# Will this change to a Trainium2 kernel pass its check?

The kernel runs 3 model parts in a row (internvit, dcn, santa) on the 8 cores of one Trainium2 chip. It is written with Tile and Bass and kept as a source tree under src/, which a build step joins into one file. The check builds it, runs it in the instruction-level simulator with the race detector on, and compares the outputs with a reference. The source before the change passes.

## The change

~~~diff
--- a/src/common/norms.py
+++ b/src/common/norms.py
@@ -1,4 +1,4 @@
-from src.common.kinds import ACT, ALU, repeat
+from src.common.kinds import ACT, ALU
 from src.common.tables import LN_EXP
 def row_stats(nc, stats, x, parts, mv=None, width=512):
     for j in parts:
@@ -12,35 +12,4 @@
     nc.scalar.activation(out, scratch, ACT.Exp, scale=-0.5)
 def center_scale(nc, out, x, mean, inv):
     nc.vector.tensor_scalar(out, x, mean, inv, ALU.subtract, ALU.mult)
-class ColumnNorm:
-    def __init__(self, env, x, ps, inv, center, square, eps, group=8):
-        self.env, self.nc, self.x, self.ps, self.inv, self.eps = env, env.nc, x, ps, inv, eps
-        self.center, self.square = center, square
-        self.chunks = x.shape[1]
-        self.groups = [slice(g, g + group) for g in range(0, self.chunks, group)]
-        self.weights = env.consts.mean[self.chunks * 128][:]
-    def _mean(self, i, x, chunks):
-        for c in range(chunks.start, chunks.stop):
-            last = self.nc.tensor.matmul(self.ps[:, i, :], self.weights, x[:, c, :], start=c == 0, stop=c == self.chunks - 1)
-        return last
-    def mean(self):
-        return [self._mean(0, self.x, g) for g in self.groups][-1]
-    def squares(self, engine="act"):
-        for g in self.groups:
-            mean, c, sq = repeat(self.ps[:, 0, :], 1, g.stop - g.start), self.center[:, g, :], self.square[:, g, :]
-            self.nc.vector.tensor_sub(c, self.x[:, g, :], mean)
-            if engine == "act":
-                self.nc.scalar.activation(sq, c, ACT.Square)
-            else:
-                self.nc.vector.tensor_mul(sq, c, c)
-    def variance(self):
-        for g in self.groups:
-            self._mean(1, self.square, g)
-        rstd(self.env, self.inv[:, 0, :], self.ps[:, 1, :], self.eps, self.inv[:, 1, :])
-    def gain(self, gain):
-        for g in self.groups:
-            self.nc.vector.tensor_mul(self.center[:, g, :], self.center[:, g, :], gain[:, g, :])
-    def scale(self, out, tokens=slice(None)):
-        inv = repeat(self.inv[:, 0, tokens], 1, self.chunks)
-        self.nc.vector.tensor_mul(out, self.center[:, :, tokens], inv)
 
--- a/src/common/rows.py
+++ b/src/common/rows.py
@@ -5,12 +5,12 @@
 def blocks(n):
     return [slice(i, min(i + 32, n)) for i in range(0, n, 32)]
 class Far:
-    def __init__(self, name, rows, width, start=0):
-        self.name, self.rows, self.width, self.start, self.tensor = name, rows, width, start, None
+    def __init__(self, name, rows, width, start=0, gap=0):
+        self.name, self.rows, self.width, self.start, self.gap, self.tensor = name, rows, width, start, gap, None
     def __call__(self, env):
         if self.tensor is None:
-            self.tensor = env.nc.dram_tensor(f"{self.name}_far", [self.rows, self.width], BF16)
-        return self.tensor[:, :]
+            self.tensor = env.nc.dram_tensor(f"{self.name}_far", [self.rows, self.width + self.gap], BF16)
+        return self.tensor[:, : self.width]
     def store(self, env, out):
         env.nc.sync.dma_start(out=out[self.start : self.start + self.rows, :], in_=self(env))
 class FarRows:
--- /dev/null
+++ b/src/common/spread.py
@@ -0,0 +1,7 @@
+def split(env, parts, rows):
+    env.nc.vector.tensor_copy(parts[:, 0], rows)
+    env.nc.vector.tensor_sub(parts[:, 1], rows, parts[:, 0])
+def spread(env, out, parts):
+    for i, part in enumerate(parts):
+        env.nc.tensor.matmul(out, env.consts.ones[:], part, start=i == 0, stop=i == 1)
+
--- a/src/internvit/back.py
+++ b/src/internvit/back.py
@@ -1,5 +1,4 @@
 from src.common import warm
-from src.common.tables import LN_EXP
 from src.internvit import finish, mlp
 from src.internvit.front import Project
 def send_part(env, half):
@@ -7,24 +6,35 @@
 def first_half(env):
     banks = env.banks.ids("iv_mlp")
     second, up = Project(env, 1, env.banks.ring("iv_second")), mlp.Up(env, 0, banks)
-    up.multiply(0, range(0, 4))
+    up.multiply(0)
+    up.multiply(1)
+    up.spread(banks[4:6])
+    for m in (0, 1):
+        up.norm(m)
+    up.multiply(2)
+    up.multiply(3)
     second.project(0)
     second.project(1)
-    up.multiply(0, range(4, 8))
-    second.center()
-    up.multiply(1, range(0, 5))
+    for m in (2, 3):
+        up.norm(m)
     second.send()
-    up.multiply(1, range(5, 8))
-    for m in range(4):
-        if m > 1:
-            up.multiply(m)
-        up.gelu(m)
-    mlp.down(env, 0, banks[5:] + banks[:5])
+    env.stream.enter("iv_down0", depth=8, after=["iv_xgall1"], upto="sa_wup_7")
+    mlp.down(env, 0, banks[5:] + banks[:5], range(0, 4))
+    second.mean()
+    mlp.down(env, 0, banks[:4], range(4, 8))
     send_part(env, 0)
+    second.variance()
+    second.keep()
 def second_half(env):
     banks = env.banks.ids("iv_mlp")
-    mlp.up(env, 1, banks[1:])
-    env.tables.use(LN_EXP)
+    up = mlp.Up(env, 1, banks[1:])
+    up.multiply(0)
+    up.multiply(1)
+    up.spread((banks[5], banks[0]))
+    up.multiply(2)
+    up.multiply(3)
+    for m in range(4):
+        up.norm(m)
     finish.scale(env, 0, finish.total(env, 0, env.banks.ring("iv_small")))
     env.exchange.gather(env.sb["dcn_xT"][:], env.sb["iv_yT0"][:], "R p c t -> S p R c t")
     mlp.down(env, 1, banks)
--- a/src/internvit/finish.py
+++ b/src/internvit/finish.py
@@ -8,5 +8,5 @@
     accumulate(env.nc, ps[:].rearrange("p c t -> p (c t)"), pairs)
     return ps
 def scale(env, half, ps):
-    add_scaled(env, "internvit_ls_m", ps, env.sb[f"iv_xbb{half}"], env.sb[f"iv_yT{half}"], range(CHUNKS))
+    add_scaled(env, env.vectors.cols("internvit_ls_m"), ps, env.sb[f"iv_xbb{half}"], env.sb[f"iv_yT{half}"], range(CHUNKS))
 
--- a/src/internvit/fold.py
+++ b/src/internvit/fold.py
@@ -1,11 +1,15 @@
+from src.common.kinds import ALU
 from src.common.matmul import accumulate
 from src.internvit.config import CHUNKS
-def bias_column(env):
-    env.nc.vector.tensor_copy(env.sb["iv_bm"][:], env.vectors.cols("internvit_b_m"))
-def bias(env, ring):
-    nc, sb, vec = env.nc, env.sb, env.vectors
-    ps = ring.next([128, 4])
+def columns(env):
+    for i, name in enumerate(("g_m", "b_m")):
+        env.nc.vector.tensor_copy(env.sb["iv_gb"][:, :, i], env.vectors.cols(f"internvit_{name}"))
+def coefficients(env, ring):
+    nc, coef = env.nc, env.sb["iv_coef"]
+    ps = ring.next([128, 4, 2])
     for m in range(4):
-        accumulate(nc, ps[:, m : m + 1], [(env.stream.chunk("iv_wup", c)[:, m * 128 : (m + 1) * 128], sb["iv_bm"][:, c : c + 1]) for c in range(CHUNKS)])
-    nc.vector.tensor_add(sb["iv_bup"][:], ps[:], vec.cols("internvit_b_up"))
+        cols = slice(m * 128, (m + 1) * 128)
+        accumulate(nc, ps[:, m, :], [(env.stream.chunk("iv_wup", c)[:, cols], env.sb["iv_gb"][:, c, :]) for c in range(CHUNKS)])
+    nc.vector.tensor_scalar(coef[:, :, 0], ps[:, :, 0], -1.0, None, ALU.mult)
+    nc.vector.tensor_add(coef[:, :, 1], ps[:, :, 1], env.vectors.cols("internvit_b_up"))
 
--- a/src/internvit/front.py
+++ b/src/internvit/front.py
@@ -7,14 +7,17 @@
     def project(self, part):
         self.ps.append(self.ring.next([128, 4, 64]))
         proj.project(self.env, self.half, self.ps[part], part)
-    def center(self):
-        self.norm = proj.Norm(self.env, self.half, self.ring)
-        self.norm.center()
     def send(self):
-        self.norm.scale()
         sb, half = self.env.sb, self.half
-        self.env.exchange.gather(sb[f"iv_h2all{half}"][:], sb[f"iv_h2{half}"][:], "R p c t -> S p R c t")
-        proj.keep(self.env, half, self.ps)
+        self.env.exchange.gather(sb[f"iv_xgall{half}"][:], sb[f"iv_xg{half}"][:], "R p c t -> S p R c t")
+        proj.keep(self.env, half, self.ps, "xb", "x1")
+    def mean(self):
+        self.statistics = proj.Statistics(self.env, self.half, self.ring)
+        self.statistics.mean()
+    def variance(self):
+        self.statistics.variance()
+    def keep(self):
+        proj.keep(self.env, self.half, self.ps, "xbb", "xbb")
 def vectors(env, ring):
     for page in (0, 1):
         env.vectors.turn(page, ring)
@@ -64,21 +67,24 @@
     sb = env.sb
     env.exchange.scatter(sb[f"iv_mixr{half}"][:], sb["iv_mixT"][:, half])
     if half == 0:
-        env.stream.enter("iv_attend0", depth=8, after=["iv_mixr0"], upto="dcn_wd3_7")
+        env.stream.enter("iv_attend0", depth=8, after=["iv_mixr0"], upto="dcn_wd3_2")
     else:
-        env.stream.enter("iv_up0", depth=8, after=["iv_h2all0", "iv_mixr1"], upto="sa_wup_7")
+        env.stream.enter("iv_up0", depth=8, after=["iv_mixr1"], upto="sa_wup_4")
+def send_first(env, first):
+    first.send()
+    env.stream.enter("iv_attend0", depth=8, after=["iv_xgall0"], upto="dcn_wd3_5")
 def attention(env, units, steps, folds):
     first = Project(env, 0, units)
     steps |= {
         6: [lambda: vectors(env, units)],
-        7: [lambda: proj.scaled_biases(env), lambda: fold.bias_column(env)],
+        7: [lambda: proj.scaled_biases(env), lambda: fold.columns(env)],
         17: [lambda: send_mix(env, 0)],
         20: [lambda: proj.residual(env, 0, units)],
         22: [lambda: first.project(0)],
-        23: [lambda: first.project(1)],
-        25: [first.center],
-        27: [first.send],
-        28: [lambda: proj.residual(env, 1, units)],
+        23: [lambda: first.project(1), lambda: send_first(env, first)],
+        25: [first.mean],
+        27: [first.variance],
+        28: [first.keep, lambda: proj.residual(env, 1, units)],
     }
     for k in range(TICKS):
         units.tick(k)
@@ -86,9 +92,7 @@
             step()
     units.finish()
     send_mix(env, 1)
-    warm.keep(env, env.banks.ids("iv_warm")[0], 6, env.sb["iv_mixT"][:, 0])
-    fold.bias(env, units)
-    warm.keep(env, env.banks.ids("iv_warm")[0], 13, env.sb["iv_mixT"][:, 0])
+    fold.coefficients(env, units)
     for step in folds:
         step()
 
--- a/src/internvit/mlp.py
+++ b/src/internvit/mlp.py
@@ -1,5 +1,8 @@
 from src.common import evac
+from src.common.kinds import ALU
+from src.common.matmul import accumulate
 from src.common.pipeline import Group
+from src.common.spread import spread
 from src.internvit.config import CHUNKS
 ALL = slice(None)
 def weights(env, name):
@@ -8,30 +11,30 @@
     def __init__(self, env, half, banks):
         self.env, self.half = env, half
         self.ps = [env.banks.take(b, [128, 512]) for b in banks[:4]]
-    def multiply(self, m, chunks=range(CHUNKS)):
-        h2 = self.env.sb[f"iv_h2all{self.half}"]
-        for c in chunks:
-            lhsT = self.env.stream.chunk("iv_wup", c)[:, m * 128 : (m + 1) * 128]
-            self.env.nc.tensor.matmul(self.ps[m][:], lhsT, h2[:, :, c, :], start=c == 0, stop=c == CHUNKS - 1)
-    def gelu(self, m):
-        evac.gelu(self.env, self.env.sb[f"iv_hid{self.half}_{m}"][:], self.ps[m][:], self.env.sb["iv_bup"][:, m : m + 1])
-def up(env, half, banks):
-    sb = env.sb
-    h2, groups = sb[f"iv_h2all{half}"], []
-    for m in range(4):
-        pairs = [(env.stream.chunk("iv_wup", c)[:, m * 128 : (m + 1) * 128], h2[:, :, c, :]) for c in range(CHUNKS)]
-        out, bias = sb[f"iv_hid{half}_{m}"][:], sb["iv_bup"][:, m : m + 1]
-        groups.append(Group([128, 512], [(ALL, pairs)], "act", lambda ps, out=out, bias=bias: evac.gelu(env, out, ps, bias), out))
-    env.pipeline.run(f"iv_up{half}", groups, banks, weights(env, "iv_wup") + [h2[:]], [sb["iv_bup"][:]])
-def down(env, half, banks):
+    def multiply(self, m):
+        xg = self.env.sb[f"iv_xgall{self.half}"]
+        cols = slice(m * 128, (m + 1) * 128)
+        accumulate(self.env.nc, self.ps[m][:], [(self.env.stream.chunk("iv_wup", c)[:, cols], xg[:, :, c, :]) for c in range(CHUNKS)])
+    def spread(self, banks):
+        env = self.env
+        for k, (name, bank) in enumerate(zip(("iv_mean", "iv_inv_m"), banks)):
+            ps = env.banks.take(bank, [128, 8, 64])
+            spread(env, ps[:], [env.sb[f"iv_stats{self.half}"][:, :, i, k, :] for i in (0, 1)])
+            env.nc.scalar.copy(env.sb[name][:], ps[:].rearrange("p r t -> p (r t)"))
+    def norm(self, m):
+        sb, pre = self.env.sb, self.env.sb[f"iv_pre{m % 2}"][:]
+        self.env.nc.vector.scalar_tensor_tensor(pre, sb["iv_mean"][:], sb["iv_coef"][:, m, 0:1], self.ps[m][:], ALU.mult, ALU.add)
+        self.env.nc.vector.tensor_mul(pre, pre, sb["iv_inv_m"][:])
+        evac.gelu(self.env, sb[f"iv_hid{self.half}_{m}"][:], pre, sb["iv_coef"][:, m, 1:2])
+def down(env, half, banks, chunks=range(CHUNKS)):
     nc, sb = env.nc, env.sb
     part, groups = sb[f"iv_part{half}"], []
     hid = [sb[f"iv_hid{half}_{k}"][:] for k in range(4)]
-    for n in range(CHUNKS):
+    for n in chunks:
         pairs = [(env.stream.chunk("iv_wdown", k)[:, n * 128 : (n + 1) * 128], hid[k]) for k in range(4)]
         engine, out = "act" if n % 2 else "dve", part[:, :, n, :]
         def empty(ps, engine=engine, out=out):
             return evac.copy(nc, engine, out, ps.rearrange("p (s t) -> p s t", t=64))
         groups.append(Group([128, 512], [(ALL, pairs)], engine, empty, part[:]))
-    env.pipeline.run(f"iv_down{half}", groups, banks, weights(env, "iv_wdown") + hid)
+    env.pipeline.run(f"iv_down{half}_{chunks.start}", groups, banks, weights(env, "iv_wdown") + hid)
 
--- a/src/internvit/plan.py
+++ b/src/internvit/plan.py
@@ -34,8 +34,13 @@
         Buf("iv_own", [64, 2, 1024], BF16, "load", "iv_proj0"),
         Buf("iv_lsb_a", [128, 8], F32, "load", "iv_proj1"),
         Buf("iv_lsb_m", [128, 8], F32, "load", "iv_proj1"),
-        Buf("iv_bm", [128, 8], BF16, "iv_attend0", "iv_proj1"),
-        Buf("iv_bup", [128, 4], F32, "iv_norm", "iv_up1"),
+        Buf("iv_lsg", [128, 8], F32, "load", "iv_up0"),
+        Buf("iv_gb", [128, 8, 2], BF16, "iv_attend0", "iv_proj1"),
+        Buf("iv_coef", [128, 4, 2], F32, "iv_proj0", "iv_up1"),
+        Buf("iv_mean", [128, 512], F32, "iv_up0", "iv_up1"),
+        Buf("iv_inv_m", [128, 512], F32, "iv_up0", "iv_up1"),
+        Buf("iv_pre0", [128, 512], F32, "iv_up0", "iv_up1"),
+        Buf("iv_pre1", [128, 512], F32, "iv_up0", "iv_up1"),
     ]
     out += [Buf("iv_inv", [128, 2, 512], F32, "iv_attend0", "iv_proj0")]
     out += [Buf(f"iv_pt{i}", [128, 512], BF16, "iv_values", "iv_proj0") for i in range(4)]
@@ -52,12 +57,15 @@
     out += halves("iv_mixr", [128, 8, 64], BF16, ("iv_values", "iv_values"), ("iv_proj0", "iv_up0"))
     out += halves("iv_xb", [128, 8, 64], F32, ("iv_attend0", "iv_attend0"), normed)
     out += halves("iv_xbb", [128, 8, 64], F32, ("iv_attend0", "iv_attend0"), ("iv_finish0", "dcn_first"))
+    out += halves("iv_xbg", [128, 8, 64], F32, ("iv_attend0", "iv_attend0"), ("iv_proj0", "iv_up0"))
     out += halves("iv_x1", [128, 8, 64], BF16, proj, normed)
     out += halves("iv_c", [128, 8, 64], BF16, proj, normed)
     out += halves("iv_sq", [128, 8, 64], BF16, proj, normed)
-    out += halves("iv_inv_m", [128, 2, 64], F32, proj, normed)
-    out += halves("iv_h2", [128, 8, 64], BF16, proj, down)
-    out += halves("iv_h2all", [128, 8, 8, 64], BF16, ("iv_values", "iv_proj1"), up)
+    out += halves("iv_row", [1, 3, 64], F32, proj, normed)
+    out += halves("iv_parts", [1, 2, 2, 64], BF16, proj, down)
+    out += halves("iv_stats", [1, 8, 2, 2, 64], BF16, ("iv_values", "iv_proj1"), up)
+    out += halves("iv_xg", [128, 8, 64], BF16, proj, down)
+    out += halves("iv_xgall", [128, 8, 8, 64], BF16, ("iv_values", "iv_proj1"), up)
     for m in range(4):
         out += [Buf(f"iv_hid{b}_{m}", [128, 512], BF16, up[b], down[b]) for b in (0, 1)]
     out += halves("iv_part", [128, 8, 8, 64], BF16, down, ("iv_up1", "dcn_deep2"))
--- a/src/internvit/proj.py
+++ b/src/internvit/proj.py
@@ -1,6 +1,7 @@
 from src.common.kinds import ALU, BF16, repeat
 from src.common.matmul import accumulate
-from src.common.norms import ColumnNorm
+from src.common.norms import rstd
+from src.common.spread import split
 from src.common.tokens import OWN
 from src.common.transpose import turn
 from src.internvit.config import CHUNKS, EPS
@@ -8,36 +9,46 @@
     nc, sb, vec = env.nc, env.sb, env.vectors
     nc.vector.tensor_mul(sb["iv_lsb_a"][:], vec.cols("internvit_ls_a"), vec.cols("internvit_b_o"))
     nc.vector.tensor_mul(sb["iv_lsb_m"][:], vec.cols("internvit_ls_m"), vec.cols("internvit_b_down"))
+    nc.vector.tensor_mul(sb["iv_lsg"][:], vec.cols("internvit_ls_a"), vec.cols("internvit_g_m"))
 def residual(env, half, ring):
     nc, sb = env.nc, env.sb
     ps = ring.next([128, CHUNKS, OWN], BF16)
     for c in range(CHUNKS):
         turn(env, ps[:, c, :], sb["iv_own"][:, half, c * 128 : (c + 1) * 128])
-    nc.vector.tensor_add(sb[f"iv_xb{half}"][:], ps[:], repeat(sb["iv_lsb_a"][:], 2, OWN))
-    nc.vector.tensor_add(sb[f"iv_xbb{half}"][:], sb[f"iv_xb{half}"][:], repeat(sb["iv_lsb_m"][:], 2, OWN))
+    xb = sb[f"iv_xb{half}"][:]
+    nc.vector.tensor_add(xb, ps[:], repeat(sb["iv_lsb_a"][:], 2, OWN))
+    nc.vector.tensor_mul(sb[f"iv_xbg{half}"][:], xb, env.vectors.spread("internvit_g_m", OWN))
+    nc.vector.tensor_add(sb[f"iv_xbb{half}"][:], xb, repeat(sb["iv_lsb_m"][:], 2, OWN))
 def project(env, half, ps, part):
     chunks = range(part * CHUNKS // 2, (part + 1) * CHUNKS // 2)
     for m in chunks:
         pairs = [(env.stream.chunk("iv_wo", r)[:, m * 128 : (m + 1) * 128], env.sb[f"iv_mixr{half}"][:, r, :]) for r in range(8)]
         accumulate(env.nc, ps[:, m - chunks.start, :], pairs)
-    add_scaled(env, "internvit_ls_a", ps, env.sb[f"iv_xb{half}"], env.sb[f"iv_x1{half}"], chunks)
-def keep(env, half, parts):
-    xbb, n = env.sb[f"iv_xbb{half}"], CHUNKS // 2
+    add_scaled(env, env.sb["iv_lsg"][:], ps, env.sb[f"iv_xbg{half}"], env.sb[f"iv_xg{half}"], chunks)
+def keep(env, half, parts, x, out):
+    n = CHUNKS // 2
     for i, ps in enumerate(parts):
-        add_scaled(env, "internvit_ls_a", ps, xbb, xbb, range(i * n, (i + 1) * n))
+        add_scaled(env, env.vectors.cols("internvit_ls_a"), ps, env.sb[f"iv_{x}{half}"], env.sb[f"iv_{out}{half}"], range(i * n, (i + 1) * n))
 def add_scaled(env, gain, ps, x, out, chunks):
     for i, m in enumerate(chunks):
-        env.nc.vector.scalar_tensor_tensor(out[:, m, :], ps[:, i, :], env.vectors.col(gain, m), x[:, m, :], ALU.mult, ALU.add)
-class Norm:
+        env.nc.vector.scalar_tensor_tensor(out[:, m, :], ps[:, i, :], gain[:, m : m + 1], x[:, m, :], ALU.mult, ALU.add)
+class Statistics:
     def __init__(self, env, half, ring):
-        x1, c, sq, inv, self.h2 = (env.sb[f"iv_{n}{half}"][:] for n in ("x1", "c", "sq", "inv_m", "h2"))
-        self.columns = ColumnNorm(env, x1, ring.next([128, 2, OWN]), inv, c, sq, EPS)
-        self.gain = env.vectors.spread("internvit_g_m", OWN)
-    def center(self):
-        self.columns.mean()
-        self.columns.squares("dve")
-    def scale(self):
-        self.columns.variance()
-        self.columns.gain(self.gain)
-        self.columns.scale(self.h2)
+        self.env, self.half, self.ps = env, half, ring.next([128, 2, OWN])
+        self.x1, self.c, self.sq, self.row, self.parts = (env.sb[f"iv_{n}{half}"][:] for n in ("x1", "c", "sq", "row", "parts"))
+        self.weights = env.consts.mean[CHUNKS * 128][:]
+    def _mean(self, i, x):
+        for c in range(CHUNKS):
+            self.env.nc.tensor.matmul(self.ps[:, i, :], self.weights, x[:, c, :], start=c == 0, stop=c == CHUNKS - 1)
+    def mean(self):
+        self._mean(0, self.x1)
+        self.env.nc.vector.tensor_sub(self.c, self.x1, repeat(self.ps[:, 0, :], 1, CHUNKS))
+        self.env.nc.vector.tensor_mul(self.sq, self.c, self.c)
+    def variance(self):
+        env, sb, half = self.env, self.env.sb, self.half
+        self._mean(1, self.sq)
+        env.nc.scalar.copy(self.row[:, 0], self.ps[0:1, 0, :])
+        rstd(env, self.row[:, 1], self.ps[0:1, 1, :], EPS, self.row[:, 2])
+        split(env, self.parts, self.row[:, 0:2])
+        env.exchange.gather(sb[f"iv_stats{half}"][:], self.parts, "R p i k t -> S p R i k t")
 
--- a/src/results.py
+++ b/src/results.py
@@ -3,7 +3,7 @@
 from src.common.rows import Far, FarRows, PairedRows
 from src.common.tokens import CUTS
 from src.santa.config import PAIR
-FAR = {"y0_1": Far("y0_1", 512, 1024, 512), "y1": Far("y1", 512, 2048), "y2": Far("y2", 192, 2048)}
+FAR = {"y0_1": Far("y0_1", 512, 1024, 512), "y1": Far("y1", 512, 2048, gap=32), "y2": Far("y2", 192, 2048)}
 Y0 = (PairedRows("y0_0", 1024), FarRows(FAR["y0_1"], 1024, CUTS[1]))
 Y1 = FarRows(FAR["y1"], 1024, CUTS[0], rows=128, split=True)
 Y2 = [FarRows(FAR["y2"], 512, [(0, PAIR, 0)], rows=PAIR, split=True, part=i, parts=2, at=64 * i) for i in (0, 1)]
--- a/src/santa/norm.py
+++ b/src/santa/norm.py
@@ -1,5 +1,6 @@
 from src.common import halves
 from src.common.kinds import repeat
+from src.common.spread import split, spread
 from src.dcn.norm import sides
 from src.santa.config import EPS, HALF, MINE, OWN, PAIR
 def tokens(env, chunks=slice(None)):
@@ -38,14 +39,10 @@
     def combine(self):
         mine, other = (self.sb["sa_statsr"][:, h::2].rearrange("p q k t -> p k q t") for h in (0, 1))
         halves.combine(self.env, self.rows[:, 0], self.rows[:, 1], self.sb["sa_scratch"][:], mine, other, EPS)
-        high, low = self.parts[:, 0], self.parts[:, 1]
-        self.nc.vector.tensor_copy(high, self.rows[:])
-        self.nc.vector.tensor_sub(low, self.rows[:], high)
+        split(self.env, self.parts[:], self.rows[:])
     def spread(self, ring):
         ps = ring.next([128, 2, 4, PAIR])
-        for i in (0, 1):
-            rhs = self.parts[:, i].rearrange("p k q t -> p (k q t)")
-            self.nc.tensor.matmul(ps[:].rearrange("p k q t -> p (k q t)"), self.env.consts.ones[:], rhs, start=i == 0, stop=i == 1)
+        spread(self.env, ps[:].rearrange("p k q t -> p (k q t)"), [self.parts[:, i].rearrange("p k q t -> p (k q t)") for i in (0, 1)])
         self.nc.vector.tensor_copy(self.sb["sa_inv"][:], ps[:, 0])
         self.nc.vector.tensor_copy(self.sb["sa_total"][:], ps[:, 1])
 
--- a/src/schedule.py
+++ b/src/schedule.py
@@ -52,10 +52,10 @@
 def layers(env):
     sb, meet = env.sb, env.exchange.open
     units, steps = front.keys_and_values(env)
-    with meet([sb[n][:] for n in ("iv_mixr0", "iv_mixr1", "iv_h2all0")], 3, "first"):
+    with meet([sb[n][:] for n in ("iv_mixr0", "iv_xgall0", "iv_stats0", "iv_mixr1")], 4, "first"):
         folds = [lambda: dcn_first.fold(env, "dcn_wd1"), lambda: dcn_first.fold(env, "dcn_wc0"), lambda: dcn_first.bias_plus_one(env)]
         front.attention(env, units, steps, folds)
-    with meet([sb[n][:] for n in ("iv_h2all1", "iv_recv0")], 2, "second"):
+    with meet([sb[n][:] for n in ("iv_xgall1", "iv_stats1", "iv_recv0")], 3, "second"):
         back.first_half(env)
     with meet([sb[n][:] for n in ("dcn_xT", "iv_recv1", "dcn_hid1r", "dcn_x1r")], 4, "third"):
         back.second_half(env)
~~~

## Review

The diff replaces the gathered normed tile iv_h2all by iv_xgall and iv_stats, and src/schedule.py raises the meet counts to 4 and 3. Starting from that hunk: how does layers open the exchange, and in which order do the phases run?

~~~text
$ cat -n src/schedule.py | sed -n '1,80p'
1	from contextlib import ExitStack
2	from src import results
3	from src.common import consts, vectors
4	from src.common.arena import Arena
5	from src.common.banks import Banks
6	from src.common.env import Env
7	from src.common.kinds import ENG, PSUM
8	from src.common.tables import LN_EXP
9	from src.dcn import config as dcn_config
10	from src.dcn import first as dcn_first
11	from src.dcn import flow as dcn_flow
12	from src.dcn import plan as dcn_plan
13	from src.dcn import weights as dcn_weights
14	from src.internvit import back, front, qkv
15	from src.internvit import config as iv_config
16	from src.internvit import plan as iv_plan
17	from src.internvit import weights as iv_weights
18	from src.santa import config as sa_config
19	from src.santa import flow as sa_flow
20	from src.santa import plan as sa_plan
21	from src.santa import weights as sa_weights
22	STAGES = ["load", "iv_norm", "iv_values", "iv_attend0", "iv_proj0", "iv_proj1", "iv_up0", "iv_down0"]
23	STAGES += ["iv_up1", "iv_finish0", "iv_down1", "dcn_first", "dcn_deep2", "dcn_cross1", "dcn_deep3", "dcn_join"]
24	STAGES += ["sa_norm", "sa_up", "sa_down", "sa_finish"]
25	def run(tc, ins, outs):
26	    with ExitStack() as stack:
27	        pool = stack.enter_context(tc.tile_pool(name="arena", bufs=1))
28	        psum = stack.enter_context(tc.tile_pool(name="banks", bufs=1, space=PSUM))
29	        weights = iv_weights.weights(ins) + dcn_weights.weights(ins) + sa_weights.weights(ins)
30	        bufs = consts.buffers(STAGES[0], STAGES[-1]) + vectors.buffers(STAGES[0], STAGES[-1])
31	        bufs += iv_plan.buffers() + dcn_plan.buffers() + sa_plan.buffers() + results.buffers()
32	        bufs += [b for w in weights for b in w.buffers()]
33	        env = Env(tc, ins, outs, Arena(pool, STAGES, bufs), Banks(psum, iv_plan.BANKS, dcn_plan.BANKS, sa_plan.BANKS))
34	        env.stream.add(iv_weights.first_loads(ins), weights)
35	        stack.enter_context(tc.manual_schedule(engines={ENG.PE, ENG.Activation, ENG.DVE, ENG.Pool, ENG.SP}))
36	        setup(env)
37	        layers(env)
38	def setup(env):
39	    env.tables.use(LN_EXP)
40	    env.rank.on(env.nc.scalar)
41	    env.stream.enter("load", depth=8, upto="dcn_wc1_15")
42	    iv_weights.early_vectors(env)
43	    qkv.prepare(env)
44	    for page, prefix, names in (
45	        (0, "internvit", iv_config.VECTORS),
46	        (0, "dcn", dcn_config.VECTORS),
47	        (1, "dcn", dcn_config.MORE_VECTORS),
48	        (1, "santa", sa_config.VECTORS),
49	    ):
50	        for v in names:
51	            env.vectors.load(page, f"{prefix}_{v}", env.ins[f"{prefix}_{v}"][:], env.nc.gpsimd)
52	def layers(env):
53	    sb, meet = env.sb, env.exchange.open
54	    units, steps = front.keys_and_values(env)
55	    with meet([sb[n][:] for n in ("iv_mixr0", "iv_mixr1", "iv_h2all0")], 3, "first"):
56	        folds = [lambda: dcn_first.fold(env, "dcn_wd1"), lambda: dcn_first.fold(env, "dcn_wc0"), lambda: dcn_first.bias_plus_one(env)]
57	        front.attention(env, units, steps, folds)
58	    with meet([sb[n][:] for n in ("iv_h2all1", "iv_recv0")], 2, "second"):
59	        back.first_half(env)
60	    with meet([sb[n][:] for n in ("dcn_xT", "iv_recv1", "dcn_hid1r", "dcn_x1r")], 4, "third"):
61	        back.second_half(env)
62	        y0 = dcn_flow.columns(env)
63	    env.order.mark("third left", env.exchange.left)
64	    with meet([sb[n][:] for n in ("dcn_hid2s", "dcn_statsr", "sa_hall", "sa_statsr")] + [results.FAR["y0_1"](env)], 5, "fourth"):
65	        spread = sa_flow.tokens(env, y0, *dcn_flow.tokens(env))
66	    with meet([sb[n][:] for n in ("sa_recv0", "sa_recv1")] + [results.FAR[n](env) for n in ("y1", "y2")], 5, "fifth"):
67	        sa_flow.perceptron(env, spread)
~~~

Lines 22-24 of src/schedule.py list the stages and line 33 hands them with the Buf lists to Arena from src/common/arena.py; lines 55-67 gave the meet counts but not placement. The new Buf lifetimes in plan.py depend on it. How does Arena pack tiles, check liveness and guard reuse of a range?

~~~text
$ cat -n src/common/arena.py | sed -n '1,80p'
1	import random
2	from src.common.kinds import size_of
3	ALIGN = 64
4	SMALL = 2048
5	PROLOGUE = 3
6	LIMIT = 207 * 1024
7	class Buf:
8	    def __init__(self, name, shape, dtype, first, last, need=None, early=None):
9	        self.name, self.shape, self.dtype, self.first, self.last = name, list(shape), dtype, first, last
10	        self.need, self.early = need, early
11	    def bytes(self):
12	        n = size_of(self.dtype)
13	        for d in self.shape[1:]:
14	            n *= d
15	        return -(-n // ALIGN) * ALIGN
16	class Plan:
17	    def __init__(self, bufs, stages, seed):
18	        self.at = {s: i for i, s in enumerate(stages)}
19	        self.stages = stages
20	        self.placed, self.offset, self.born = [], {}, {}
21	        fixed, rng = [b for b in bufs if b.first is not None], random.Random(seed)
22	        rng.shuffle(fixed)
23	        weight = {b.name: b.bytes() * rng.uniform(1, 8) for b in fixed}
24	        fixed.sort(key=lambda b: (self.at[b.last] < PROLOGUE, -weight[b.name]))
25	        fits = all(self.put(b, self.at[b.first]) for b in fixed)
26	        born, self.lateness = 0, 0 if fits else float("inf")
27	        for b in bufs if fits else ():
28	            if b.first is None:
29	                tries = range(max(born, self.at[b.early]), self.at[b.need] + 1)
30	                born = next((s for s in tries if self.put(b, s)), len(stages))
31	                self.lateness += born * b.bytes() if born < len(stages) else float("inf")
32	    def put(self, b, born):
33	        last, n = self.at[b.last], b.bytes()
34	        assert born <= last, b.name
35	        busy = sorted((o, o + m) for o, m, lo, hi in self.placed if lo <= last and born <= hi)
36	        gaps, end = [], 0
37	        for o, e in busy + [(LIMIT, LIMIT)]:
38	            if o - end >= n:
39	                gaps.append((end, o))
40	            end = max(end, e)
41	        if not gaps:
42	            return False
43	        small = n < SMALL and b.first is not None
44	        spot = gaps[-1][1] - n if small else gaps[0][0] if b.first is None else min(gaps, key=lambda g: g[1] - g[0])[0]
45	        self.placed.append((spot, n, born, last))
46	        self.offset[b.name], self.born[b.name] = spot, self.stages[born]
47	        return True
48	def best_plan(bufs, stages, tries=200):
49	    plan = min((Plan(bufs, stages, seed) for seed in range(tries)), key=lambda p: p.lateness)
50	    assert plan.lateness < float("inf"), "arena: no plan fits"
51	    return plan
52	class Arena:
53	    def __init__(self, pool, stages, bufs):
54	        self.pool = pool
55	        self.bufs = {b.name: b for b in bufs}
56	        assert len(self.bufs) == len(bufs), "two buffers of one name"
57	        self.plan = best_plan(bufs, stages)
58	        self.tiles = {}
59	    def __getitem__(self, name):
60	        if name not in self.tiles:
61	            b = self.bufs[name]
62	            self.tiles[name] = self.pool.tile(b.shape, b.dtype, name=name, tag=name, offset=self.plan.offset[name])
63	        return self.tiles[name]
~~~

src/common/arena.py lines 32-46 answered placement: ranges may be shared where stage intervals are disjoint, and lines 59-62 create a tile at first use, without checking the stage. Hazard one: second.mean, variance and keep now run inside the iv_down0 part of first_half. Which last stages do proj, normed, up and down give in plan.py?

~~~text
$ cat -n src/internvit/plan.py | sed -n '1,80p'
1	from src.common.arena import Buf
2	from src.common.kinds import BF16, F32
3	BANKS = {
4	    "iv_warm": (0,),
5	    "iv_turned": (4, 5, 6, 7),
6	    "iv_qkv": (2, 3),
7	    "iv_early_scores": (0, 1),
8	    "iv_scores": (0, 1, 2, 3),
9	    "iv_shifted": (4, 5),
10	    "iv_mixed": (6, 7),
11	    "iv_mlp": (0, 1, 2, 3, 4, 5),
12	    "iv_small": (6, 7),
13	    "iv_second": (6, 7, 4),
14	    "y0_0": (6, 4, 0, 1),
15	    "y0_1": (7,),
16	}
17	def halves(name, shape, dtype, first, last):
18	    return [Buf(f"{name}{b}", shape, dtype, first[b], last[b]) for b in (0, 1)]
19	def buffers():
20	    out = [
21	        Buf("iv_h", [128, 4, 1024], BF16, "iv_norm", "iv_norm"),
22	        Buf("iv_stats", [128, 8, 2, 6], F32, "iv_norm", "iv_norm"),
23	        Buf("iv_mv", [128, 8, 2], F32, "iv_norm", "iv_norm"),
24	        Buf("iv_rstd", [128, 8, 2], F32, "iv_norm", "iv_norm"),
25	        Buf("iv_hT", [128, 8, 1024], BF16, "iv_norm", "iv_values"),
26	        Buf("iv_wq", [128, 8, 128], BF16, "load", "iv_norm"),
27	        Buf("iv_wk", [128, 8, 128], BF16, "load", "iv_norm"),
28	        Buf("iv_wv", [128, 8, 128], BF16, "load", "iv_values"),
29	        Buf("iv_rows", [128, 128], BF16, "load", "iv_values"),
30	        Buf("iv_early_raw", [128, 16], BF16, "load", "iv_norm"),
31	        Buf("iv_early", [128, 16], F32, "load", "iv_norm"),
32	        Buf("iv_v", [128, 8, 256], BF16, "load", "iv_proj0"),
33	        Buf("iv_mixT", [128, 2, 8, 64], BF16, "iv_attend0", "iv_down0"),
34	        Buf("iv_own", [64, 2, 1024], BF16, "load", "iv_proj0"),
35	        Buf("iv_lsb_a", [128, 8], F32, "load", "iv_proj1"),
36	        Buf("iv_lsb_m", [128, 8], F32, "load", "iv_proj1"),
37	        Buf("iv_bm", [128, 8], BF16, "iv_attend0", "iv_proj1"),
38	        Buf("iv_bup", [128, 4], F32, "iv_norm", "iv_up1"),
39	    ]
40	    out += [Buf("iv_inv", [128, 2, 512], F32, "iv_attend0", "iv_proj0")]
41	    out += [Buf(f"iv_pt{i}", [128, 512], BF16, "iv_values", "iv_proj0") for i in range(4)]
42	    out += [Buf(f"iv_tops{u}", [128, 4, 2], F32, "load", "iv_proj0") for u in range(4)]
43	    out += [Buf(f"iv_x{t}", [128, 1024], BF16, "load", "iv_norm") for t in range(8)]
44	    for h in (0, 1):
45	        out += [
46	            Buf(f"iv_q{h}", [128, 1024], BF16, "load", "iv_proj0"),
47	            Buf(f"iv_k{h}", [128, 1024], BF16, "load", "iv_proj0"),
48	            Buf(f"iv_max{h}", [128, 4, 65], BF16, "load", "iv_proj0"),
49	        ]
50	    proj, up, down, finish = (("iv_proj0", "iv_proj1"), ("iv_up0", "iv_up1"), ("iv_down0", "iv_down1"), ("iv_finish0", "dcn_first"))
51	    normed = ("iv_proj0", "iv_down0")
52	    out += halves("iv_mixr", [128, 8, 64], BF16, ("iv_values", "iv_values"), ("iv_proj0", "iv_up0"))
53	    out += halves("iv_xb", [128, 8, 64], F32, ("iv_attend0", "iv_attend0"), normed)
54	    out += halves("iv_xbb", [128, 8, 64], F32, ("iv_attend0", "iv_attend0"), ("iv_finish0", "dcn_first"))
55	    out += halves("iv_x1", [128, 8, 64], BF16, proj, normed)
56	    out += halves("iv_c", [128, 8, 64], BF16, proj, normed)
57	    out += halves("iv_sq", [128, 8, 64], BF16, proj, normed)
58	    out += halves("iv_inv_m", [128, 2, 64], F32, proj, normed)
59	    out += halves("iv_h2", [128, 8, 64], BF16, proj, down)
60	    out += halves("iv_h2all", [128, 8, 8, 64], BF16, ("iv_values", "iv_proj1"), up)
61	    for m in range(4):
62	        out += [Buf(f"iv_hid{b}_{m}", [128, 512], BF16, up[b], down[b]) for b in (0, 1)]
63	    out += halves("iv_part", [128, 8, 8, 64], BF16, down, ("iv_up1", "dcn_deep2"))
64	    out += halves("iv_recv", [128, 8, 512], BF16, ("iv_proj1", "iv_up1"), finish)
65	    out += [Buf("iv_yT0", [128, 8, 64], BF16, "iv_finish0", "dcn_deep2"), Buf("iv_yT1", [128, 8, 64], BF16, "dcn_first", "dcn_cross1")]
66	    return out
~~~

plan.py line 51 ends normed for half 1 at iv_down0, so hazard one is closed for x1, c, sq, xb and row. Still open: the weight loads that stream.enter issues under changed upto and after, meet counts 4 and 3, the stats gather, banks and tables. Where are enter, open, gather and rstd defined, and in which files?

~~~text
$ grep -rnE 'def (enter|chunk|open|gather|scatter|rstd|use|take|ring|ids|next|left|gelu|project|cols|spread|turn|run|keep|send_part)\b|upto|after=|stream\.' src
src/internvit/proj.py:18:def project(env, half, ps, part):
src/internvit/proj.py:21:        pairs = [(env.stream.chunk("iv_wo", r)[:, m * 128 : (m + 1) * 128], env.sb[f"iv_mixr{half}"][:, r, :]) for r in range(8)]
src/internvit/proj.py:24:def keep(env, half, parts):
src/internvit/norm_in.py:44:    def turn(self, tiles=range(4)):
src/internvit/norm_in.py:48:    def spread(self):
src/internvit/mlp.py:14:            lhsT = self.env.stream.chunk("iv_wup", c)[:, m * 128 : (m + 1) * 128]
src/internvit/mlp.py:16:    def gelu(self, m):
src/internvit/mlp.py:22:        pairs = [(env.stream.chunk("iv_wup", c)[:, m * 128 : (m + 1) * 128], h2[:, :, c, :]) for c in range(CHUNKS)]
src/internvit/mlp.py:31:        pairs = [(env.stream.chunk("iv_wdown", k)[:, n * 128 : (n + 1) * 128], hid[k]) for k in range(4)]
src/internvit/front.py:7:    def project(self, part):
src/internvit/front.py:67:        env.stream.enter("iv_attend0", depth=8, after=["iv_mixr0"], upto="dcn_wd3_7")
src/internvit/front.py:69:        env.stream.enter("iv_up0", depth=8, after=["iv_h2all0", "iv_mixr1"], upto="sa_wup_7")
src/internvit/fold.py:9:        accumulate(nc, ps[:, m : m + 1], [(env.stream.chunk("iv_wup", c)[:, m * 128 : (m + 1) * 128], sb["iv_bm"][:, c : c + 1]) for c in range(CHUNKS)])
src/internvit/scores.py:57:    def next(self, shape, dtype=F32):
src/internvit/back.py:5:def send_part(env, half):
src/schedule.py:25:def run(tc, ins, outs):
src/schedule.py:34:        env.stream.add(iv_weights.first_loads(ins), weights)
src/schedule.py:41:    env.stream.enter("load", depth=8, upto="dcn_wc1_15")
src/dcn/first.py:23:    first = accumulate(nc, ps[:], [(env.stream.chunk(weight, c)[:, m * 128 : (m + 1) * 128], sb["dcn_xT"][:, :, c, :]) for c in range(8)])
src/dcn/flow.py:22:    env.stream.enter("dcn_deep2", depth=8, behind="third left", upto="sa_wdown_3")
src/dcn/rest.py:5:def chunk(env, out, weight, x, biases, m):
src/dcn/rest.py:7:    pairs = [(env.stream.chunk(weight, c)[:, cols], part) for c, part in enumerate(x)]
src/common/transpose.py:1:def turn(env, out, in_):
src/common/warm.py:1:def keep(env, bank, times, moving):
src/common/banks.py:9:    def take(self, bank, shape, dtype=F32):
src/common/banks.py:16:    def ids(self, use):
src/common/banks.py:18:    def ring(self, use):
src/common/banks.py:23:    def next(self, shape, dtype=F32):
src/common/stream.py:27:    def chunk(self, name, c):
src/common/stream.py:30:    def enter(self, stage, depth=1, behind=None, after=(), upto=None):
src/common/stream.py:32:        n = next((i for i, name in enumerate(names) if name == upto or plan.at[plan.born[name]] > plan.at[stage]), len(names))
src/common/tables.py:6:    def use(self, name):
src/common/evac.py:15:def gelu(env, out, ps, bias):
src/common/rows.py:32:    def turn(self, env, ring, src):
src/common/rows.py:42:    def turn(self, env, ring, sources):
src/common/vectors.py:21:    def turn(self, page, ring):
src/common/vectors.py:26:    def cols(self, name):
src/common/vectors.py:33:    def spread(self, name, width):
src/common/exchange.py:8:    def open(self, landing, transfers, stream):
src/common/exchange.py:27:    def gather(self, out, mine, pattern="R p f -> S p R f"):
(50 lines in all)
~~~

The grep pointed to src/common/stream.py lines 27-32 for chunk and enter, where line 32 stops at upto or at a later born stage; src/common/exchange.py lines 8 and 27 hold open and gather. Hazard two: loads with fewer waits or a queue blocked ahead. What does enter wait on, and can a load land on a live tile?

~~~text
$ cat -n src/common/stream.py | sed -n '1,60p'
1	from collections import Counter
2	from src.common.arena import Buf
3	from src.common.kinds import BF16
4	RING = 8
5	class Weight:
6	    def __init__(self, name, w, need, last, per=1, early="load", folded=None):
7	        self.name, self.w, self.per = name, w, per
8	        self.k, self.n = w.shape
9	        self.early, self.need, self.last, self.folded = early, need, last, folded
10	    def buffers(self):
11	        n, shape, whole = self.k // 128 // self.per, [128, self.per, self.n], (self.last, self.need)
12	        ends = [(self.folded, self.folded) if self.folded and 2 * i >= n else whole for i in range(n)]
13	        return [Buf(f"{self.name}_{i}", shape, BF16, None, *ends[i], self.early) for i in range(n)]
14	    def loads(self):
15	        rows = 128 * self.per
16	        for i in range(self.k // rows):
17	            yield f"{self.name}_{i}", self.w[i * rows : (i + 1) * rows, :].rearrange("(c p) n -> p c n", p=128)
18	class Stream:
19	    def __init__(self, env):
20	        self.env = env
21	        self.sems = [env.tc.alloc_semaphore(f"stream{i}") for i in range(RING)]
22	        self.turn = 0
23	        self.waiting, self.per = [], {}
24	    def add(self, first, weights):
25	        self.per = {w.name: w.per for w in weights}
26	        self.waiting = first + [load for w in weights for load in w.loads()]
27	    def chunk(self, name, c):
28	        per = self.per[name]
29	        return self.env.sb[f"{name}_{c // per}"][:, c % per, :]
30	    def enter(self, stage, depth=1, behind=None, after=(), upto=None):
31	        plan, names = self.env.sb.plan, [name for name, _ in self.waiting]
32	        n = next((i for i, name in enumerate(names) if name == upto or plan.at[plan.born[name]] > plan.at[stage]), len(names))
33	        now, self.waiting = self.waiting[:n], self.waiting[n:]
34	        if now:
35	            self.issue([(self.env.sb[name][:], src) for name, src in now], depth, behind, [self.env.sb[n][:] for n in after], f"stream_{now[0][0]}")
36	    def issue(self, loads, depth, behind, after, name):
37	        nc, counts, flying, done = self.env.nc, Counter(), [], {}
38	        with self.env.tc.tile_critical(name=name, done=done) as section:
39	            if behind:
40	                self.env.order.hold(section, behind)
41	            if after:
42	                nc.sync.keepalive_nop([nc.sync.lower_ap(ap) for ap in after])
43	            for out, src in loads:
44	                if len(flying) >= depth:
45	                    nc.sync.wait_ge(*flying[-depth])
46	                sem = self.sems[self.turn % RING]
47	                self.turn += 1
48	                counts[sem.num] += 16
49	                flying.append((sem, counts[sem.num]))
50	                nc.sync.dma_start(out=out, in_=src).then_inc(sem, 16)
51	                done[flying[-1]] = [out, *after]
52	                after = []
~~~

The preceding grep pointed to src/common/exchange.py lines 8 and 27 for open and gather, which the diff uses with counts 4 and 3 and the pattern with R p i k t. Hazard three: a count or a landing order that other transfers can meet. How does open use its transfer number and the landing list?

~~~text
$ cat -n src/common/exchange.py | sed -n '1,70p'
1	from contextlib import contextmanager
2	from src.common.rank import CORES, GROUP
3	from src.common.routes import Route, arms
4	class Exchange:
5	    def __init__(self, tc):
6	        self.tc, self.cc, self.left = tc, None, None
7	    @contextmanager
8	    def open(self, landing, transfers, stream):
9	        with self.tc.collective(replica_groups=GROUP, shared_outs=landing, sems=transfers + 1, stream=stream) as self.cc:
10	            self.used, self.sources, self.counted = 0, [], 0
11	            yield
12	            assert self.used == transfers, (self.used, transfers)
13	            if len(self.sources) > self.counted:
14	                self.leave()
15	    def leave(self):
16	        new, self.counted = self.sources[self.counted :], len(self.sources)
17	        inc = len(new) * self.tc.nc.gpsimd.remote_dma_broadcast_local_sem_inc
18	        self.left = self.cc.wait_inc(self.cc.sems[0], inc, acquire_for_writing=new, block_collective=True)
19	    def next_sem(self):
20	        self.used += 1
21	        return self.cc.sems[self.used]
22	    def _broadcast(self, out, mine, **form):
23	        sem = self.next_sem()
24	        inc = self.cc.remote_dma_broadcast_einops(out, mine, remote_sem=sem, local_sem=self.cc.sems[0], **form)
25	        self.sources.append(mine)
26	        self.cc.wait_inc(sem, inc, acquire=[out])
27	    def gather(self, out, mine, pattern="R p f -> S p R f"):
28	        self._broadcast(out, mine, repeat=pattern)
29	    def scatter(self, out, mine, pattern="R p S f -> S p R f"):
30	        self._broadcast(out, mine, rearrange=pattern)
31	    def swap(self, landing, mine, slots=False):
32	        sem = self.next_sem()
33	        for arm, rank in arms(self.tc):
34	            to, out = Route(arm, rank ^ 1), landing[:, rank % 2, :] if slots else landing
35	            self.cc.remote_dma(out, mine, remote_sem=sem, pid=to.pid, routing_id=to.routing_id, dma_engine_mask=to.engines)
36	            self.cc.wait_inc(sem, Route(arm, rank, rank ^ 1).engines.bit_count(), acquire=[landing])
37	    def send_to_zero(self, pieces, whole):
38	        sem = self.next_sem()
39	        for arm, rank in arms(self.tc):
40	            to = Route(arm, 0)
41	            for out, mine in pieces(rank):
42	                self.cc.remote_dma(out, mine, remote_sem=sem, pid=to.pid, routing_id=to.routing_id, dma_engine_mask=to.engines)
43	            if rank == 0:
44	                arrivals = [Route(arm, 0, sender).engines.bit_count() * len(list(pieces(sender))) for sender in range(CORES)]
45	                self.cc.wait_inc(sem, sum(arrivals), acquire=[whole])
~~~

src/common/exchange.py line 12 checks the transfer total and lines 19-26 give each transfer its own semaphore in order; stream.py line 42 waits on after, lines 36-52 issue in order. The new rows are one partition wide, and the padded y1 is a slice. Where are eps, ones, ACT tables, gather and FAR used?

~~~text
$ grep -rnE 'tables\.use|consts\.(eps|ones|mean)|eps\b|ones\b|gather\(|FAR\[|results\.FAR|self\.tensor\b|rstd\(' src
src/internvit/norm_in.py:15:    rstd(env, inv[:, 0:1], mv[:, 1:2], EPS, inv[:, 1:2])
src/internvit/front.py:16:        self.env.exchange.gather(sb[f"iv_h2all{half}"][:], sb[f"iv_h2{half}"][:], "R p c t -> S p R c t")
src/internvit/front.py:70:def attention(env, units, steps, folds):
src/internvit/front.py:72:    steps |= {
src/internvit/front.py:85:        for step in steps.get(k, []):
src/internvit/back.py:27:    env.tables.use(LN_EXP)
src/internvit/back.py:29:    env.exchange.gather(env.sb["dcn_xT"][:], env.sb["iv_yT0"][:], "R p c t -> S p R c t")
src/schedule.py:39:    env.tables.use(LN_EXP)
src/schedule.py:54:    units, steps = front.keys_and_values(env)
src/schedule.py:57:        front.attention(env, units, steps, folds)
src/schedule.py:64:    with meet([sb[n][:] for n in ("dcn_hid2s", "dcn_statsr", "sa_hall", "sa_statsr")] + [results.FAR["y0_1"](env)], 5, "fourth"):
src/schedule.py:66:    with meet([sb[n][:] for n in ("sa_recv0", "sa_recv1")] + [results.FAR[n](env) for n in ("y1", "y2")], 5, "fifth"):
src/dcn/norm.py:25:            nc.tensor.matmul(out, self.env.consts.mean[FIRST * 128][:], sb["dcn_x2"][:, m, :], start=m == 0, stop=m == FIRST - 1)
src/dcn/norm.py:38:        nc, sb, weights = self.nc, self.sb, self.env.consts.mean[MINE * 128][:]
src/common/halves.py:3:def combine(env, inv, total, scratch, mine, other, eps):
src/common/halves.py:9:    rstd(env, inv, b, eps, a)
src/common/evac.py:16:    env.tables.use(GELU)
src/common/rows.py:9:        self.name, self.rows, self.width, self.start, self.tensor = name, rows, width, start, None
src/common/rows.py:11:        if self.tensor is None:
src/common/rows.py:12:            self.tensor = env.nc.dram_tensor(f"{self.name}_far", [self.rows, self.width], BF16)
src/common/rows.py:13:        return self.tensor[:, :]
src/common/consts.py:5:    out = [Buf("identity", [P, P], BF16, first, last), Buf("eps", [P, 2], F32, first, last), Buf("ones", [1, P], BF16, first, last)]
src/common/consts.py:9:        self.identity, self.eps, self.ones = sb["identity"], sb["eps"], sb["ones"]
src/common/consts.py:10:        nc.gpsimd.memset(self.ones[:], 1.0)
src/common/consts.py:15:        nc.vector.memset(self.eps[:, 0:1], 1e-6)
src/common/consts.py:16:        nc.vector.memset(self.eps[:, 1:2], 1e-5)
src/common/consts.py:21:        return {1e-6: self.eps[:, 0:1], 1e-5: self.eps[:, 1:2]}[value]
src/common/exchange.py:27:    def gather(self, out, mine, pattern="R p f -> S p R f"):
src/common/softmax.py:8:    env.tables.use(LN_EXP)
src/common/softmax.py:12:    env.tables.use(LN_EXP)
src/common/norms.py:8:def rstd(env, out, var, eps, scratch):
src/common/norms.py:10:    env.tables.use(LN_EXP)
src/common/norms.py:11:    nc.scalar.activation(scratch, var, ACT.Ln, bias=env.consts.eps_for(eps)[: var.shape[0]])
src/common/norms.py:16:    def __init__(self, env, x, ps, inv, center, square, eps, group=8):
src/common/norms.py:17:        self.env, self.nc, self.x, self.ps, self.inv, self.eps = env, env.nc, x, ps, inv, eps
src/common/norms.py:21:        self.weights = env.consts.mean[self.chunks * 128][:]
src/common/norms.py:39:        rstd(self.env, self.inv[:, 0, :], self.ps[:, 1, :], self.eps, self.inv[:, 1, :])
src/results.py:7:Y0 = (PairedRows("y0_0", 1024), FarRows(FAR["y0_1"], 1024, CUTS[1]))
src/results.py:8:Y1 = FarRows(FAR["y1"], 1024, CUTS[0], rows=128, split=True)
src/results.py:9:Y2 = [FarRows(FAR["y2"], 512, [(0, PAIR, 0)], rows=PAIR, split=True, part=i, parts=2, at=64 * i) for i in (0, 1)]
(46 lines in all)
~~~

norms.py line 11 cuts the eps bias to var.shape[0] and consts.py line 5 gives ones one partition, so the one-row operands fit; norms.py line 10 selects LN_EXP itself. Hazard four: front.py puts first.variance and first.keep at ticks 27 and 28. How does next at scores.py line 57 hand out banks against the ticks?

~~~text
$ cat -n src/internvit/scores.py | sed -n '25,85p'
25	        softmax.minus_max(self.nc, self.sb[f"iv_max{UNITS[u][1]}"][:, :, 64:65], self.sb[f"iv_tops{u}"][:])
26	    def turn_maxima(self, u):
27	        ps = self.rows[u] = self.plain.next([65, 4, 128])
28	        for i in range(4):
29	            self.nc.tensor.matmul(ps[:, i, :], self.sb[f"iv_max{UNITS[u][1]}"][:, i, :], self.env.consts.identity[:], start=True, stop=True)
30	    def shift(self, u):
31	        half, h = UNITS[u]
32	        ps = self.rows.pop(u)
33	        self.nc.scalar.copy(self.sb[f"iv_q{h}"][64:65, half * 512 : (half + 1) * 512], ps[64:65].rearrange("p i n -> p (i n)"))
34	    def shifted_scores(self, tick):
35	        u, t = divmod(tick, 8)
36	        half, h = UNITS[u]
37	        ps = self.scores[tick] = self.shifted.next([128, 512])
38	        lhsT, rhs = self.sb[f"iv_k{h}"][:, t * 128 : (t + 1) * 128], self.sb[f"iv_q{h}"][:, half * 512 : (half + 1) * 512]
39	        self.nc.tensor.matmul(ps[:], lhsT, rhs, start=True, stop=True)
40	    def weights(self, tick):
41	        softmax.weights(self.env, self.sb[f"iv_pt{tick % 4}"][:], self.scores.pop(tick)[:], SCALE)
42	    def gather_values(self, tick):
43	        u, t = divmod(tick, 8)
44	        h = UNITS[u][1]
45	        if t == 0:
46	            self.acc[u] = self.mixed.next([128, 512])
47	        lhsT = self.sb["iv_v"][:, t, 128 * h : 128 * h + 128]
48	        self.nc.tensor.matmul(self.acc[u][:], lhsT, self.sb[f"iv_pt{tick % 4}"][:], start=t == 0, stop=t == 7)
49	    def divide(self, u):
50	        half, h = UNITS[u]
51	        acc, inv = self.acc.pop(u), self.sb["iv_inv"]
52	        mine, sums = slice(64 * h, 64 * h + 64), slice(64 - 64 * h, 128 - 64 * h)
53	        softmax.inverse(self.env, inv[mine, 0, :], acc[sums, :], inv[mine, 1, :])
54	        for first, n, row in CUTS[half]:
55	            out = self.sb["iv_mixT"][mine, half, :, first : first + n]
56	            self.nc.vector.tensor_mul(out, pick(acc[mine, :], half, first, n, row), pick(inv[mine, 0, :], half, first, n, row))
57	    def next(self, shape, dtype=F32):
58	        return self.plain.next(shape, dtype)
59	    def tick(self, k):
60	        self.weights(k)
61	        if k in SHIFT:
62	            self.shift(SHIFT[k])
63	        if k in DIVIDE:
64	            self.divide(DIVIDE[k])
65	        if k + 1 < TICKS:
66	            self.shifted_scores(k + 1)
67	        if k in LEAST:
68	            self.least(LEAST[k])
69	        for piece in MAXIMA.get(k, []):
70	            self.row_maxima(*piece)
71	        if k:
72	            self.gather_values(k - 1)
73	        if k in LEAST:
74	            self.turn_maxima(LEAST[k])
75	    def finish(self):
76	        self.gather_values(TICKS - 1)
77	        self.divide(3)
~~~

scores.py line 58 answered that next draws from plain, and lines 27 and 68-74 show turn_maxima and perhaps row_maxima drawing from it too; the two projection banks must now live until tick 28. Which banks does plain ring over, and at which ticks do MAXIMA, LEAST and SHIFT fall?

~~~text
$ cat -n src/internvit/scores.py | sed -n '1,25p'
1	from src.common import softmax
2	from src.common.kinds import F32
3	from src.common.tokens import CUTS, pick
4	from src.internvit.config import SCALE
5	UNITS = [(0, 0), (0, 1), (1, 0), (1, 1)]
6	TICKS = 8 * len(UNITS)
7	MAXIMA = {i: [(1, i, 0), (1, i, 1)] for i in range(4)}
8	MAXIMA.update({4 + i: [(2, i // 2, i % 2)] for i in range(8)})
9	MAXIMA.update({12 + i: [(3, i // 2, i % 2)] for i in range(8)})
10	LEAST = {4: 1, 12: 2, 20: 3}
11	SHIFT = {5: 1, 13: 2, 21: 3}
12	DIVIDE = {9: 0, 17: 1, 25: 2}
13	class Attention:
14	    def __init__(self, env):
15	        self.env, self.nc, self.sb = env, env.nc, env.sb
16	        self.plain, self.shifted, self.mixed = (env.banks.ring(f"iv_{use}") for use in ("scores", "shifted", "mixed"))
17	        self.scores, self.acc, self.rows = {}, {}, {}
18	    def row_maxima(self, u, i, b):
19	        half, h = UNITS[u]
20	        q, k, t = self.sb[f"iv_q{h}"], self.sb[f"iv_k{h}"], 4 * half + i
21	        ps = self.plain.next([128, 512])
22	        self.nc.tensor.matmul(ps[:], q[:, t * 128 : (t + 1) * 128], k[:, b * 512 : (b + 1) * 512], start=True, stop=True)
23	        softmax.row_max(self.nc, self.sb[f"iv_tops{u}"][:, i, b : b + 1], ps[:])
24	    def least(self, u):
25	        softmax.minus_max(self.nc, self.sb[f"iv_max{UNITS[u][1]}"][:, :, 64:65], self.sb[f"iv_tops{u}"][:])
~~~

MAXIMA ends at tick 19 and LEAST and SHIFT at 20 and 21; after turn_maxima at 20, plain draws residual, two projections, statistics, then residual at 28 after keep, so no projection bank is reused before keep if the ring is the four banks of plan.py line 8. Still open: tile overlap at offsets, semaphore reset between stream sections, padded landing. What decides these in lib?

~~~text
$ grep -rnE 'def (tile_critical|collective|remote_dma_broadcast_einops|keepalive_nop|alloc_semaphore|wait_inc)\b|shared_outs|offset=.*overlap|overlap.*(tile|offset)|acquire_for_writing' lib/concourse
(library or docs, not printed)
~~~

The grep pointed to lib/concourse/tile_rust.pyi line 849 for tile_critical and tile_autobufs.py line 3614 for an overlap refusal; neither overlap nor semaphore reset is settled yet. stream.py lines 37-51 restart counts from zero in each section, and the diff adds two sections. What does tile_critical promise about done semaphores left by an earlier section?

~~~text
$ cat -n lib/concourse/tile_rust.pyi | sed -n '849,925p'
(library or docs, not printed)
~~~

The stub at tile_rust.pyi lines 849-855 gives a signature and no promise on semaphore reset, so that hazard stays open, as does iv_gb: fold.coefficients reads it after enter of iv_up0, past its last stage iv_proj1. What do the docs say on done semaphores, overlapping explicit offsets and shared_outs slices?

~~~text
$ grep -rnE 'tile_critical|done=|offset=|overlapp|released tile|shared_outs|reuses? (a|the) (slot|range|address)' docs
(library or docs, not printed)
~~~

The docs search pointed to programming-models/02-tile.md lines 48 and 147: Tile still adds waits for overlapping offsets, and done values count from section entry, so sections may share a semaphore; it showed nothing on sliced landings. Open remain iv_gb's actual offset, the pipeline's inside and the padded y1. Does the changed kernel pass?

## Verdict

1. The change gathers iv_xg before normalising, sends iv_stats separately and runs half 1's statistics among the iv_down0 work.
2. Memory: arena.py lines 32-46 share bytes between disjoint stage intervals. plan.py line 51 keeps x1, c, sq, xb and row of half 1 to iv_down0; iv_xbg1 and iv_lsg end at iv_up0, and second.project precedes the iv_down0 loads. Closed.
3. iv_gb ends at iv_proj1 but is read after enter of iv_up0; iv_bm had the same interval. Its offset was not computed, and Tile adds waits for overlapping offsets. Open; this weighs most, as a load could wait for a later read. Likely harmless.
4. Banks: scores.py lines 7-11 draw maxima until tick 20; after that come residual, two projections and statistics, four draws, before keep at 28. The ring is likely plan.py line 8, four banks. In first_half, statistics take bank 4 and the second down group uses 0 to 3. Likely closed; the pipeline was not read.
5. Counts: first has four transfers, second has xgall1, stats1 and likely one send; exchange.py lines 12 and 19-26 give each its own semaphore. Stream sections may share semaphores, since done values count from entry.
6. One-row operands: norms.py line 11 cuts eps; consts.py line 5 makes ones one row.
7. Algebra: mean times minus the column sum, plus the product, times inverse, plus bias equals the old result up to rounding.
8. Padded y1 as landing was not checked. Open, likely harmless. Outcome: passes.

Forecast: passes.

## The check

~~~text
tile_stack_internvit_dcn_santa.py: 52 modules, 1669 lines
Relative error of output 0 in the simulator: 2.886e-03
Relative error of output 1 in the simulator: 4.900e-03
Relative error of output 2 in the simulator: 5.467e-03
1 passed
~~~

## What the pass rests on

The check answered that the kernel passes, with relative errors of 2.886e-03, 4.900e-03 and 5.467e-03 in the three outputs. In back.py, mean and variance of the second half now straddle a down group given banks[:4], while plan.py line 13 ends iv_second at bank 4. How does src/common/banks.py hand out a bank?

~~~text
$ cat -n src/common/banks.py | sed -n '1,40p'
1	from src.common.kinds import F32, size_of
2	BANK_BYTES, COUNT = 2048, 8
3	class Banks:
4	    def __init__(self, pool, *plans):
5	        self.pool, self.taken = pool, 0
6	        self.plan = {use: ids for plan in plans for use, ids in plan.items()}
7	        assert len(self.plan) == sum(map(len, plans)), "two uses of one name"
8	        assert all(0 <= i < COUNT for ids in self.plan.values() for i in ids)
9	    def take(self, bank, shape, dtype=F32):
10	        n = size_of(dtype)
11	        for d in shape[1:]:
12	            n *= d
13	        assert n <= BANK_BYTES
14	        self.taken += 1
15	        return self.pool.tile(list(shape), dtype, name=f"bank{bank}_{self.taken}", tag=f"bank{bank}", offset=bank * BANK_BYTES)
16	    def ids(self, use):
17	        return self.plan[use]
18	    def ring(self, use):
19	        return Ring(self, self.plan[use])
20	class Ring:
21	    def __init__(self, banks, ids):
22	        self.banks, self.ids, self.turn = banks, ids, 0
23	    def next(self, shape, dtype=F32):
24	        bank = self.ids[self.turn % len(self.ids)]
25	        self.turn += 1
26	        return self.banks.take(bank, shape, dtype)
~~~

banks.py line 15 answered that each take allocates a tile at the fixed offset of its bank with a shared tag; banks.py itself holds no check on users. The down group in mlp.py takes its banks through Group and run. How does src/common/pipeline.py take and write them?

~~~text
$ cat -n src/common/pipeline.py | sed -n '1,80p'
1	class Group:
2	    def __init__(self, shape, parts, engine, evacuate, out, cook=None, cooked=()):
3	        self.shape, self.parts, self.engine, self.evacuate, self.out = shape, parts, engine, evacuate, out
4	        self.cook, self.cooked = cook, cooked
5	class Pipeline:
6	    def __init__(self, env):
7	        self.env = env
8	        self.made = env.tc.alloc_semaphore("groups_made")
9	        self.cooked = env.tc.alloc_semaphore("groups_cooked")
10	        self.empty = {e: env.tc.alloc_semaphore(f"groups_emptied_{e}") for e in ("act", "dve")}
11	    def run(self, name, groups, banks, reads, act_reads=(), dve_reads=()):
12	        nc, made, empty, done = self.env.nc, self.made, self.empty, {}
13	        engines = {"act": nc.scalar, "dve": nc.vector}
14	        counts, last, cooked = {"act": 0, "dve": 0}, [], 0
15	        tiles = [self.env.banks.take(b, groups[0].shape) for b in banks[: len(groups)]]
16	        with self.env.tc.tile_critical(name=name, done=done):
17	            for i, g in enumerate(groups):
18	                ps = tiles[i % len(tiles)]
19	                if i >= len(tiles):
20	                    nc.tensor.wait_ge(*last[i - len(tiles)])
21	                mixed = len({str(view) for view, _ in g.parts}) < len(g.parts)
22	                for n, (view, pairs) in enumerate(g.parts):
23	                    for j, (lhsT, rhs) in enumerate(pairs):
24	                        start = j == 0 and not (mixed and n)
25	                        mm = nc.tensor.matmul(ps[view], lhsT, rhs, start=start, stop=j == len(pairs) - 1, skip_group_check=mixed)
26	                mm.then_inc(made, 1)
27	                engines["dve" if g.cook else g.engine].wait_ge(made, i + 1)
28	                counts[g.engine] += 1
29	                if g.cook:
30	                    counts["dve"] += 1
31	                    cooked += 2
32	                    start, off, end = g.cook
33	                    start(ps[:]).then_inc(self.cooked, 1)
34	                    nc.vector.wait_ge(self.cooked, cooked - 1)
35	                    off(ps[:]).then_inc(empty["dve"], 1)
36	                    nc.vector.wait_ge(empty["dve"], counts["dve"])
37	                    end(ps[:]).then_inc(self.cooked, 1)
38	                    nc.scalar.wait_ge(self.cooked, cooked)
39	                    last.append((empty["dve"], counts["dve"]))
40	                else:
41	                    last.append((empty[g.engine], counts[g.engine]))
42	                g.evacuate(ps[:]).then_inc(empty[g.engine], 1)
43	                done.setdefault((empty[g.engine], counts[g.engine]), []).extend([g.out, *g.cooked])
44	            done.setdefault((made, len(groups)), []).extend(reads)
45	            if cooked:
46	                done.setdefault((self.cooked, cooked), []).extend(dve_reads)
47	            for i, t in enumerate(tiles):
48	                done.setdefault(last[range(i, len(groups), len(tiles))[-1]], []).append(t[:])
49	            done.get((empty["act"], counts["act"]), []).extend(act_reads)
~~~

pipeline.py line 15 answered: run takes a tile for each bank from the front of banks, at most one per group, four here, and lines 16-25 write them in one section; nothing there checks for another holder. The earlier docs search pointed to 02-tile.md line 48. Does a tile's first write wait for uses of an earlier overlapping tile that are traced later?

~~~text
$ cat -n docs/trainium-docs/programming-models/02-tile.md | sed -n '44,92p'
(library or docs, not printed)
~~~

The docs answered at 02-tile.md line 48: for tiles placed with offset=, a first write is held back until the last use of the tiles written earlier on the same bytes. second.variance, traced after the second down group, still uses the statistics bank. Does the build refuse the kernel when that group is given bank 4 instead of stopping at bank 3?

In src/internvit/back.py the second down group gets banks[:4], which are banks 0 to 3 by plan.py line 11, while second.mean has placed its statistics in bank 4, third in iv_second at plan.py line 13. second.variance uses that tile after the group. With banks[1:5] the group takes bank 4 between them: its first write waits for the last use of the statistics tile, an Activation read in rstd, which follows the matmuls of second.variance, and those stand later in the fixed order of PE. The scheduler should find this cycle.

~~~diff
--- a/src/internvit/back.py
+++ b/src/internvit/back.py
@@ -21,7 +21,7 @@
     env.stream.enter("iv_down0", depth=8, after=["iv_xgall1"], upto="sa_wup_7")
     mlp.down(env, 0, banks[5:] + banks[:5], range(0, 4))
     second.mean()
-    mlp.down(env, 0, banks[:4], range(4, 8))
+    mlp.down(env, 0, banks[1:5], range(4, 8))
     send_part(env, 0)
     second.variance()
     second.keep()
~~~

A deadlock is likely at the build, before the 8 cores run: Tile's scheduler should report the section iv_down0_4 or a tile of bank 4 waiting for the slot or release of the earlier bank 4 statistics tile.

~~~text
tile_stack_internvit_dcn_santa.py: 52 modules, 1669 lines
E   concourse.bass_interp.DeadlockException: Deadlock detected!
E   Tile sa_wdown_1_1814 (needed by I-9549, InstRemoteWaitInc from src/common/stream.py:38) is waiting for a slot of tag 'sa_wdown_1' (without tag= or offset=, a tile's tag is its name) of pool 'arena' (bufs=1); live tiles on the bytes of that tag's free slots: iv_wup_0_142, iv_wup_1_143.
E   Tile bank4_112_1458 (needed by I-9499, InstRemoteWaitInc from src/common/pipeline.py:16) is waiting for a slot of tag 'bank4' of pool 'banks' (bufs=1); all of that tag's slots are held by bank4_108_1440.
E   If the tiles on a line above must be live at the same time, raise bufs= for their tag or give some of them another tag.
E   If tiles on the same bytes must be live at the same time, give one of them other bytes, for example with offset= or a larger ring window.
Core 0 deadlocked waiting for tile slot sa_wdown_1_1814 (space=SB, bytes=524288, tag=Some("sa_wdown_1_arena_95")) in I-9549
Core 0 deadlocked waiting for tile slot bank4_112_1458 (space=PSUM, bytes=262144, tag=Some("bank4_banks_98")) in I-9499
(cores stuck: [0]; every core's waits and its program are in check.log)
1 failed
~~~

## Why

In src/internvit/back.py second.mean puts its statistics in bank 4, the third draw from iv_second (plan.py line 13), and second.variance, traced after the second down group, still uses that tile. The passing version gives that group banks 0 to 3. With banks[1:5], the build deadlocks: bank4_112_1458, needed at pipeline.py:16, waits for the slot held by bank4_108_1440. By the take numbers of banks.py lines 14-15, 108 directly precedes the group's 109 to 112, so it is the statistics tile. The run bears out the bank choice; it also prints a wait of sa_wdown_1_1814. It does not isolate the meet counts, iv_gb or padded y1. In these versions, the down groups of first_half that held took no bank 4 between first and last use of the second half's statistics; the one that did deadlocked.

Read before the verdict: src/schedule.py:1-80, src/common/arena.py:1-80, src/internvit/plan.py:1-80, src/common/stream.py:1-60, src/common/exchange.py:1-70, src/internvit/scores.py:25-85, src/internvit/scores.py:1-25, lib/concourse/tile_rust.pyi:849-925.
